# Will this change to a Trainium2 kernel pass its check?

The kernel runs 3 model parts in a row (loftr, citri, dsdec) on the 8 cores of one Trainium2 chip. It is written with Tile and Bass and kept as a source tree under src/, which a build step joins into one file. The check builds it, runs it in the instruction-level simulator with the race detector on, and compares the outputs with a reference. The source before the change passes.

## The change

~~~diff
--- a/src/citri/down.py
+++ b/src/citri/down.py
@@ -49,21 +49,22 @@
             nc.vector.tensor_scalar(a.psend[:, o, :], out, bias, None, OP.add).then_inc(k.dve, 1)
     late = sum(o >= 5 for o in blocks)
     return n._replace(pe=n.pe + len(blocks), act=n.act + len(blocks) - late, dve=n.dve + late)
+OWN = (6, 5)
 def own(k, n, blocks):
     for o in blocks:
-        out = k.a.f32(6 + o // 4)[:, o % 4 * 128:o % 4 * 128 + 128]
+        out = k.a.f32(OWN[o // 4])[:, o % 4 * 128:o % 4 * 128 + 128]
         product(k, out, ((block(k.a.wdown, i, o), k.a.hid2[:, i, 0, 0:128]) for i in range(8)), start=o % 4 == 0, stop=False, shared=True)
     return n
-def parts(k, n):
+def parts(k, n, h):
+    a = k.a
     k.nc.tensor.wait_ge(k.pair.parts, HALF)
-    for h in range(2):
-        k.nc.tensor.matmul(k.a.f32(6 + h), k.a.ident[:], k.a.precv[:, 4 * h:4 * h + 4, :], start=False, stop=True, skip_group_check=True).then_inc(k.pe, 1)
-    return n._replace(pe=n.pe + 2)
-def gated(k, n, h, pe):
+    k.nc.tensor.matmul(a.f32(OWN[h]), a.ident[:], a.precv[:, 4 * h:4 * h + 4, :], start=False, stop=True, skip_group_check=True).then_inc(k.pe, 1)
+    return n._replace(pe=n.pe + 1)
+def gated(k, n, blocks, pe):
     a = k.a
     k.nc.vector.wait_ge(k.pe, pe)
-    for o in range(4 * h, 4 * h + 4):
-        src = a.f32(6 + h)[:, o % 4 * 128:o % 4 * 128 + 128]
+    for o in blocks:
+        src = a.f32(OWN[o // 4])[:, o % 4 * 128:o % 4 * 128 + 128]
         k.nc.vector.scalar_tensor_tensor(a.y1T[:, o, :], src, a.gl[:, 2, o:o + 1], a.y0o[:, o % 4, :], OP.mult, OP.add).then_inc(k.dve, 1)
-    return n._replace(dve=n.dve + 4)
+    return n._replace(dve=n.dve + len(blocks))
 
--- a/src/citri/out.py
+++ b/src/citri/out.py
@@ -1,7 +1,7 @@
 def turn(k, n, dve, mark):
     nc, a = k.nc, k.a
+    nc.tensor.wait_ge(k.dve, dve)
     for b in range(8):
-        nc.tensor.wait_ge(k.dve, dve - 7 + max(b, 4))
         ins = nc.tensor.transpose(a.bf(6)[:, b * 128:b * 128 + 128], a.y1T[:, b, :], a.ident[:])
     ins.then_inc(k.pe, 1)
     nc.scalar.wait_ge(k.pe, n.pe + 1)
--- a/src/citri/plan.py
+++ b/src/citri/plan.py
@@ -3,6 +3,6 @@
     "ones10 vc2 diag wdown vr3 vc3 csb cs turn ub mu2 c2 c2q rs3 pat qs qpad whose "
 )
 PAIR = (
-    "brow pat y0o gb2 h3 h3p hid2 vc2 wup wdown wsq wuk ysb lat4 lat5 rot latT3 vc3 wq3 wkv wex "
+    "brow pat y0o gb2 h3 h3p hid2 vc2 wup wdown wsq wuk ysb latT3 vc3 wq3 wkv wex "
 )
 
--- a/src/common/kernel.py
+++ b/src/common/kernel.py
@@ -7,7 +7,7 @@
 RING = 8
 SMALL = "gains taps citri dsdec edge x0 x1 loftr keys values latent bdown"
 SECTIONS = "state dense pair gate attend project mlp final"
-MARKS = "taps begun norm3 state gate kvs qs mixs os hid3 pair y0 y0r y1r h3 parts rows1 y1 out0 out1 out2 out3"
+MARKS = "taps begun begun1 norm3 state gate kvs qs mixs os hid3 pair y0 y0r y1r h3 parts rows1 y1 out0 out1 out2 out3"
 ROWS = "y0 y1 fs"
 class Kernel:
     def __init__(self, tc, ins, outs):
--- a/src/dsdec/cache.py
+++ b/src/dsdec/cache.py
@@ -28,17 +28,16 @@
             copy(k.a.latT[first + i][:, 2 * h:2 * h + 2, :].rearrange("p c s -> p (c s)"), k.a.bf(pair[h])).then_inc(sem, 1)
     m = len(banks)
     return n._replace(act=n.act + (0 if alone else m), dve=n.dve + (len(halves) * m if alone else m))
-def latents(k, n, first, banks):
-    banks = [(x, y, (k.act, n.act + left), (k.dve, n.dve + left)) for x, y, left in banks]
+def latents(k, n, first, *banks):
     return copied(k, turned(k, n, first, banks), first, banks, n.pe)
-def rotary(k, n, banks):
+def rotary(k, n, i, bank, *free):
     nc, a = k.nc, k.a
     stream.wait(nc.tensor, k, ROT)
-    for i in range(3):
-        bank = a.bf(banks[i])
-        transposes.turn(k, banks[i], ((a.rot[:, 2 * i + b, j, :], b * 512 + j * 128) for b in range(2) for j in range(4))).then_inc(k.pe, 1)
-        engine, copy, sem = ((nc.scalar, nc.scalar.copy, k.act) if i == 1 else (nc.vector, nc.vector.tensor_copy, k.dve))
-        engine.wait_ge(k.pe, n.pe + i + 1)
-        copy(a.rotT[:, 2 * i:2 * i + 2, :].rearrange("p b s -> p (b s)"), bank[0:64, :]).then_inc(sem, 1)
-    return n._replace(pe=n.pe + 3, act=n.act + 1, dve=n.dve + 2)
+    for sem, value in free:
+        nc.tensor.wait_ge(sem, value)
+    transposes.turn(k, bank, ((a.rot[:, 2 * i + b, j, :], b * 512 + j * 128) for b in range(2) for j in range(4))).then_inc(k.pe, 1)
+    engine, copy, sem = ((nc.scalar, nc.scalar.copy, k.act) if i == 1 else (nc.vector, nc.vector.tensor_copy, k.dve))
+    engine.wait_ge(k.pe, n.pe + 1)
+    copy(a.rotT[:, 2 * i:2 * i + 2, :].rearrange("p b s -> p (b s)"), a.bf(bank)[0:64, :]).then_inc(sem, 1)
+    return n._replace(pe=n.pe + 1, act=n.act + (i == 1), dve=n.dve + (i != 1))
 
--- a/src/dsdec/latent.py
+++ b/src/dsdec/latent.py
@@ -15,11 +15,11 @@
     nc.vector.tensor_tensor(a.newg[:], lat, spread(a.vc3[:, VEC["g_c"]:VEC["g_c"] + 4], 2, 6), OP.mult).then_inc(k.dve, 1)
     nc.vector.tensor_copy(a.krt[:], a.bf(0)[0:64, 24:30]).then_inc(k.dve, 1)
     return n._replace(act=n.act + 1, dve=n.dve + 2)
-def sums(k, n):
+def sums(k, n, g):
     nc, a = k.nc, k.a
-    nc.tensor.wait_ge(k.act, n.act)
+    nc.tensor.wait_ge(k.act, g.act)
     product(k, a.f32(1)[:, 0:6], ((a.ones5[:], a.lsq[:, c * 6:c * 6 + 6]) for c in range(4))).then_inc(k.pe, 1)
-    nc.tensor.wait_ge(k.dve, n.dve)
+    nc.tensor.wait_ge(k.dve, g.dve)
     nc.tensor.matmul(a.f32(2)[0:64, 0:6], a.turn[:], a.krt[:], start=True, stop=True).then_inc(k.pe, 1)
     nc.scalar.wait_ge(k.pe, n.pe + 1)
     nc.scalar.activation(out=a.lrs[:], in_=a.f32(1)[:, 0:6], func=AF.Ln, bias=a.eps[:, 1:2]).then_inc(k.act, 1)
--- a/src/dsdec/load.py
+++ b/src/dsdec/load.py
@@ -13,12 +13,11 @@
     return stream.pieces((k.a.wq3[:], k.ins["dsdec_w_q"].rearrange("(b p) c -> p b c", p=128), ()))
 def latent(k):
     k.nc.sync.dma_start(out=k.a.wkv[:], in_=k.ins["dsdec_w_kv"].rearrange("(b p) c -> p b c", p=128)).then_inc(k.small.latent, 16)
-def second(k):
-    return [*(cache(k, b) for b in range(4, 6)), rotary(k)]
 def third(k):
-    return [*(values(k, b) for b in range(4)), (k.a.wo3[:], k.ins["dsdec_w_o"].rearrange("(b p) c -> p b c", p=128), ())]
+    return [*(cache(k, b) for b in range(4, 6)), rotary(k), *(values(k, b) for b in range(4))]
 def fourth(k):
-    return [*stream.pieces(columns_of(k, k.a.wgate, "gate")), *stream.pieces(columns_of(k, k.a.wupg, "up")), *down(k)]
+    o = k.a.wo3[:], k.ins["dsdec_w_o"].rearrange("(b p) c -> p b c", p=128), ()
+    return [o, *stream.pieces(columns_of(k, k.a.wgate, "gate")), *stream.pieces(columns_of(k, k.a.wupg, "up")), *down(k)]
 def down(k):
     w = k.ins["dsdec_w_down"].rearrange("(r i) c -> i r c", r=8)
     t = k.a.wdown3[:].rearrange("p (r o) c -> p r o c", o=3)
--- a/src/dsdec/plan.py
+++ b/src/dsdec/plan.py
@@ -1,10 +1,10 @@
 LAT, WUK, WQ, ROT, WUV, WO, WGATE, WUP, WDOWN = (2, 7, 14, 15, 24, 25), 22, 17, 26, 27, 31, 32, 36, 40
 GATE = (
-    "ident eps e2r sq sqb vc2 gl wex wuk x3f x3 x3q r3 r3c ones10 wq3 wkv qn qr turn wukT rot rotT lat4 lat5 latT4 latT5 wuv0 wuv1 wuv2 wuv3 wo3 wdown hid2 precv y0o y1T "
+    "ident eps e2r sq sqb vc2 gl wex wuk x3f x3 x3q r3 r3c ones10 wq3 wkv qn qr turn wukT rot rotT lat4 lat5 latT4 latT5 wuv0 wuv1 wuv2 wuv3 wdown hid2 "
 )
 ATTEND = (
-    "ones5 ident eps qall qpad kvall latn lsq newg lrs vc3 krt turn latT0 latT1 latT2 latT3 latT4 latT5 rotT newT P smx sown snew dg PT whose pn PTn lat0 lat1 lat2 lat3 lat4 lat5 ctxT wuv0 wuv1 wuv2 "
-    "wuv3 wgate wupg wdown3 fall "
+    "wdown hid2 precv gl y0o y1T ones5 ident eps qall qpad kvall latn lsq newg lrs vc3 krt turn latT0 latT1 latT2 latT3 latT4 latT5 rotT newT P smx sown snew dg PT whose pn PTn lat0 lat1 lat2 lat3 lat4 lat5 ctxT wuv0 wuv1 wuv2 "
+    "wuv3 wo3 wgate wupg wdown3 fall "
 )
 PROJECT = (
     "ones5 wo3 mixall "
--- a/src/dsdec/scores.py
+++ b/src/dsdec/scores.py
@@ -1,6 +1,6 @@
 from src.common.gemm import product
 from src.common.ops import AX, OP
-BANKS, NEW = (4, 6), 5
+BANKS, NEW = (4, 7), 3
 def pack(k, n):
     for h, (copy, sem) in enumerate(((k.nc.vector.tensor_copy, k.dve), (k.nc.scalar.copy, k.act))):
         src = k.a.qall[:].rearrange("p r (c h) b -> p h c b r", h=2)[:, h]
--- a/src/schedule.py
+++ b/src/schedule.py
@@ -126,7 +126,6 @@
         stream.behind(k, 1)
         stream.run(k, plan2.WSQ, [load2.squeeze(k), load3.keys(k), load2.excite(k)])
         load3.latent(k)
-        stream.run(k, plan3.LAT[4], load3.second(k))
         n = up.run(k, n, False, free=[before - 3 + b for b in range(4)], between=down.rows(k, n, before))
         n = cache.copied(k, n._replace(pe=n.pe + 1), 3, two, pe)
         n = gate.sums(k, n, k.mark.gate)
@@ -139,57 +138,59 @@
     return n
 def third(k, n):
     a = k.a
-    with section(k, "gate", "01234567", plan3.GATE, ("kvs", 1, "kvs"), ("qs", 2, "qs y1r")):
+    with section(k, "gate", "0123456", plan3.GATE, ("kvs", 1, "kvs"), ("qs", 2, "qs")):
         stream.behind(k, 2)
-        stream.run(k, plan3.WUV, load3.third(k))
+        stream.run(k, plan3.LAT[4], load3.third(k))
         t = cache.turn_keys(k, n, 5)
         n = gate.excite(k, t, lambda n: cache.copy_keys(k, n, 5, t.pe))
         n = down.own(k, n, range(4))
         n = gate.forward(k, n)
         n = q = query3.project(k, n)
         n = query3.absorb(k, n, q, k.mark.qs, k.mark.kvs)
-        n = w = down.parts(k, down.own(k, n, range(4, 8)))
-        n = down.gated(k, n, 0, w.pe - 1)
-        k.nc.tensor.wait_ge(k.mark.qs, 2)
-        k.nc.tensor.wait_ge(k.mark.kvs, 1)
-        n = cache.rotary(k, n, (1, 2, 3))
-        n = g = down.gated(k, n, 1, w.pe)
-        n = cache.latents(k, n, 4, ((4, 0, 0), (5, 1, 0)))
-        n = out2.turn(k, n, g.dve, k.mark.y1r)
+        n = r = cache.rotary(k, n, 0, 2)
+        n = cache.rotary(k, n, 1, 0, (k.act, q.act))
+        n = cache.latents(k, n, 4, (5, 1, (k.mark.qs, 2), (k.mark.qs, 2)))
+        n = cache.latents(k, n, 5, (3, 2, (k.mark.kvs, 1), (k.dve, r.dve)))
+        n = cache.rotary(k, n, 2, 4)
         close(k, n, "gate")
     return n
 def fourth(k, n):
-    with section(k, "attend", "01234567", plan3.ATTEND, ("mixs", 1, "mixs")):
+    with section(k, "attend", "01234567", plan3.ATTEND, ("mixs", 1, "mixs"), ("begun1", 1, "y1r")):
+        k.nc.gpsimd.nop().then_inc(k.mark.begun1, 1)
         stream.behind(k, 3)
-        stream.run(k, plan3.WGATE, load3.fourth(k))
+        stream.run(k, plan3.WO, load3.fourth(k))
         t = latent.turn(k, n)
         n = p = scores.pack(k, t)
         n = final.blank(k, n)
         n = vectors.pad(k, vectors.pad(k, n, k.a.wgate), k.a.wupg)
+        n = y = down.parts(k, down.own(k, n, range(4, 6)), 0)
+        n = down.gated(k, n, range(2), y.pe)
         n = g = latent.gains(k, n, t.pe)
+        n = down.gated(k, n, range(2, 4), y.pe)
         k.nc.tensor.wait_ge(k.act, p.act)
         k.nc.tensor.wait_ge(k.dve, p.dve)
         n = scores.past(k, n, 0, range(2))
-        n = key = latent.sums(k, n)
+        n = key = latent.sums(k, n, g)
         n = u = scores.past(k, n, 0, range(2, 5))
         n = weights.maximum(k, n, 0, u.pe)
         n = scores.new(k, n, key.dve)
         n = b = weights.bias(k, n, 0)
         n = e = weights.powers(k, n, 0, b.dve)
         n = v = scores.past(k, n, 1, range(5))
+        n = y = down.parts(k, down.own(k, n, range(6, 8)), 1)
         n = f = weights.factors(k, n, 0, e.act)
         n = c = weights.turn(k, n, 0, f.dve)
         n = weights.maximum(k, n, 1, v.pe)
         n = b = weights.bias(k, n, 1)
         n = x = latent.back(k, n, key.dve)
-        consts.warm(k, 7, 8)
+        n = y = down.gated(k, n, range(4, 8), y.pe)
         n = e = weights.powers(k, n, 1, b.dve)
+        n = out2.turn(k, n, y.dve, k.mark.y1r)
         n = context.context(k, n, 0, (0, 1), ((k.act, c.act), (k.dve, x.dve)))
         n = f = weights.factors(k, n, 1, e.act)
         n = c = weights.turn(k, n, 1, f.dve)
         n = context.context(k, n, 0, (2, 3), ())
         n = context.context(k, n, 1, range(4), ((k.dve, c.dve),))
-        consts.warm(k, 7, 4)
         n = context.copies(k, n, n.pe)
         n = context.mix(k, n, k.mark.mixs)
         consts.warm(k, 3, 24)
@@ -210,20 +211,20 @@
     n = third(k, n)
     query3.scatter(k)
     stream.release(k)
+    n = fourth(k, n)
     with solo(k, "rows1", k.y1[:, :], a.y1r[:]):
         rows.send(k, (out2.places(k, k.y1), k.far.y1, k.sent.y1, ((k.mark.y1r, 1),)))
         k.nc.gpsimd.nop().then_inc(k.mark.rows1, 1)
     k.tc.no_sync_barrier()
-    n = fourth(k, n)
-    with solo(k, "y0", k.y0[:, :], a.y0r[:]):
-        rows.landed(k, k.y0, k.far.y0, pieces[0], out.places(k, k.y0), k.own.y0, (k.mark.y0r, 1), k.mark.y0)
-    rows.store(k, k.y0[:, :], k.outs[0][:, :])
     oproj3.gather_mix(k)
     with section(k, "project", "34", plan3.PROJECT, ("os", 1, "os")):
         n = oproj3.oproj(k, n, k.mark.os)
         consts.warm(k, 3, 32)
         close(k, n, "project")
-    oproj3.gather_o(k)
+    with solo(k, "y0", k.y0[:, :], a.y0r[:]):
+        rows.landed(k, k.y0, k.far.y0, pieces[0], out.places(k, k.y0), k.own.y0, (k.mark.y0r, 1), k.mark.y0)
+    sent = oproj3.gather_o(k)
+    rows.store(k, k.y0[:, :], k.outs[0][:, :], sent)
     with section(k, "mlp", "2356", plan3.MLP, ("hid3", 1, "hid3")):
         consts.warm(k, 6, 16)
         n = mlp3.norm(k, n)
~~~

## Review

The diff moves part of the y1 work (own for blocks 4 to 7, parts, gated and out2.turn) from third to fourth in src/schedule.py and adds a mark begun1. This read asks in which order sections and streams stand around lines 126 to 179 of src/schedule.py.

~~~text
$ cat -n src/schedule.py | sed -n '100,179p'
100	                return out.copy(k, out.turn(k, n), n.pe + 2, (0,))
101	            if i == 1:
102	                return cache.turned(k, n, 2, one)
103	            if i == 2:
104	                n = cache.copied(k, n, 2, one, pe[1], alone=True, halves=(0,))
105	                two.append((7, 6, (k.act, 0), (k.dve, n.dve)))
106	                return n
107	            k.nc.scalar.wait_ge(k.act, n.act)
108	            k.nc.scalar.nop().then_inc(k.mark.norm3, 1)
109	            k.nc.scalar.preload_act_table_set("gelu_apprx_tanh_and_others")
110	            return out.copy(k, cache.turned(k, n, 3, two), pe[0] + 2, (1, 2))
111	        n = norm2.run(k, n, c, fill)
112	        k.nc.vector.wait_ge(k.dve, n.dve)
113	        k.nc.vector.nop().then_inc(k.mark.h3, 1)
114	        h3 = n.dve
115	        n = cache.copied(k, n, 2, one, pe[1], alone=True, halves=(1,))
116	        k.nc.scalar.wait_ge(k.act, n.act)
117	        k.nc.scalar.nop().then_inc(k.mark.y0r, 1)
118	        close(k, n, "dense")
119	    k.tc.no_sync_barrier()
120	    return n, h3, pe[3], two
121	def half(k, n, dve, pe, two):
122	    with section(k, "pair", "012367", plan2.PAIR, ("gate", 3, "e2s psend", "45")):
123	        n = up.run(k, n, True, dve)
124	        n = vectors.gains(k, n, k.a.wq3, 0, 384, *(stream.landed(k, plan3.WQ + i) for i in range(stream.PIECES)))
125	        before = n.act
126	        stream.behind(k, 1)
127	        stream.run(k, plan2.WSQ, [load2.squeeze(k), load3.keys(k), load2.excite(k)])
128	        load3.latent(k)
129	        stream.run(k, plan3.LAT[4], load3.second(k))
130	        n = up.run(k, n, False, free=[before - 3 + b for b in range(4)], between=down.rows(k, n, before))
131	        n = cache.copied(k, n._replace(pe=n.pe + 1), 3, two, pe)
132	        n = gate.sums(k, n, k.mark.gate)
133	        m, act = n, n.act
134	        n = down.partial(k, n, range(1), act)
135	        n = gate.squeeze(k, n, k.mark.gate)
136	        n = vectors.gains(k, n, k.a.wkv, 0, 72, (k.small.latent, 16))
137	        n = down.partial(k, n, range(1, 8), act)
138	        close(k, n, "pair")
139	    return n
140	def third(k, n):
141	    a = k.a
142	    with section(k, "gate", "01234567", plan3.GATE, ("kvs", 1, "kvs"), ("qs", 2, "qs y1r")):
143	        stream.behind(k, 2)
144	        stream.run(k, plan3.WUV, load3.third(k))
145	        t = cache.turn_keys(k, n, 5)
146	        n = gate.excite(k, t, lambda n: cache.copy_keys(k, n, 5, t.pe))
147	        n = down.own(k, n, range(4))
148	        n = gate.forward(k, n)
149	        n = q = query3.project(k, n)
150	        n = query3.absorb(k, n, q, k.mark.qs, k.mark.kvs)
151	        n = w = down.parts(k, down.own(k, n, range(4, 8)))
152	        n = down.gated(k, n, 0, w.pe - 1)
153	        k.nc.tensor.wait_ge(k.mark.qs, 2)
154	        k.nc.tensor.wait_ge(k.mark.kvs, 1)
155	        n = cache.rotary(k, n, (1, 2, 3))
156	        n = g = down.gated(k, n, 1, w.pe)
157	        n = cache.latents(k, n, 4, ((4, 0, 0), (5, 1, 0)))
158	        n = out2.turn(k, n, g.dve, k.mark.y1r)
159	        close(k, n, "gate")
160	    return n
161	def fourth(k, n):
162	    with section(k, "attend", "01234567", plan3.ATTEND, ("mixs", 1, "mixs")):
163	        stream.behind(k, 3)
164	        stream.run(k, plan3.WGATE, load3.fourth(k))
165	        t = latent.turn(k, n)
166	        n = p = scores.pack(k, t)
167	        n = final.blank(k, n)
168	        n = vectors.pad(k, vectors.pad(k, n, k.a.wgate), k.a.wupg)
169	        n = g = latent.gains(k, n, t.pe)
170	        k.nc.tensor.wait_ge(k.act, p.act)
171	        k.nc.tensor.wait_ge(k.dve, p.dve)
172	        n = scores.past(k, n, 0, range(2))
173	        n = key = latent.sums(k, n)
174	        n = u = scores.past(k, n, 0, range(2, 5))
175	        n = weights.maximum(k, n, 0, u.pe)
176	        n = scores.new(k, n, key.dve)
177	        n = b = weights.bias(k, n, 0)
178	        n = e = weights.powers(k, n, 0, b.dve)
179	        n = v = scores.past(k, n, 1, range(5))
~~~

These lines show gate listing bank string 01234567, the tiles qs and y1r handed over together at mark qs, and second() streaming at plan3.LAT[4] inside pair. This read, following fourth onward, asks where the rest of fourth, run and the releases stand.

~~~text
$ cat -n src/schedule.py | sed -n '180,258p'
180	        n = f = weights.factors(k, n, 0, e.act)
181	        n = c = weights.turn(k, n, 0, f.dve)
182	        n = weights.maximum(k, n, 1, v.pe)
183	        n = b = weights.bias(k, n, 1)
184	        n = x = latent.back(k, n, key.dve)
185	        consts.warm(k, 7, 8)
186	        n = e = weights.powers(k, n, 1, b.dve)
187	        n = context.context(k, n, 0, (0, 1), ((k.act, c.act), (k.dve, x.dve)))
188	        n = f = weights.factors(k, n, 1, e.act)
189	        n = c = weights.turn(k, n, 1, f.dve)
190	        n = context.context(k, n, 0, (2, 3), ())
191	        n = context.context(k, n, 1, range(4), ((k.dve, c.dve),))
192	        consts.warm(k, 7, 4)
193	        n = context.copies(k, n, n.pe)
194	        n = context.mix(k, n, k.mark.mixs)
195	        consts.warm(k, 3, 24)
196	        close(k, n, "attend")
197	    return n
198	def run(k):
199	    a = k.a
200	    pieces = [len(rows.sends(places[0])) for places in (out.places(k, k.y0), out2.places(k, k.y1))]
201	    n = first(k)
202	    state.gather(k)
203	    n, *two = second(k, n)
204	    pair.norm(k, lambda arm: rows.arm_sends(k, arm, out.places(k, k.y0), k.far.y0, k.sent.y0, ((k.mark.y0r, 1),)), k.y0[:, :], a.y0r[:])
205	    stream.release(k)
206	    n = half(k, n, *two)
207	    gate.gather(k)
208	    stream.release(k)
209	    pair.parts(k, n)
210	    n = third(k, n)
211	    query3.scatter(k)
212	    stream.release(k)
213	    with solo(k, "rows1", k.y1[:, :], a.y1r[:]):
214	        rows.send(k, (out2.places(k, k.y1), k.far.y1, k.sent.y1, ((k.mark.y1r, 1),)))
215	        k.nc.gpsimd.nop().then_inc(k.mark.rows1, 1)
216	    k.tc.no_sync_barrier()
217	    n = fourth(k, n)
218	    with solo(k, "y0", k.y0[:, :], a.y0r[:]):
219	        rows.landed(k, k.y0, k.far.y0, pieces[0], out.places(k, k.y0), k.own.y0, (k.mark.y0r, 1), k.mark.y0)
220	    rows.store(k, k.y0[:, :], k.outs[0][:, :])
221	    oproj3.gather_mix(k)
222	    with section(k, "project", "34", plan3.PROJECT, ("os", 1, "os")):
223	        n = oproj3.oproj(k, n, k.mark.os)
224	        consts.warm(k, 3, 32)
225	        close(k, n, "project")
226	    oproj3.gather_o(k)
227	    with section(k, "mlp", "2356", plan3.MLP, ("hid3", 1, "hid3")):
228	        consts.warm(k, 6, 16)
229	        n = mlp3.norm(k, n)
230	        n = mlp3.gate(k, n, k.mark.hid3)
231	        consts.warm(k, 6, 24)
232	        close(k, n, "mlp")
233	    with solo(k, "y1", k.y1[:, :], a.y1r[:]):
234	        rows.landed(k, k.y1, k.far.y1, pieces[1], out2.places(k, k.y1), k.own.y1, (k.mark.y1r, 1), k.mark.y1)
235	    sent = mlp3.gather_hidden(k)
236	    rows.store(k, k.y1[:, :], k.outs[1][:, :], sent)
237	    with section(k, "final", "01234", plan3.FINAL, *((f"out{q}", 1, f"y2r{q}") for q in range(4))):
238	        n = d = down3.down(k, n)
239	        final.send(k, d, [(sent, count, rows.FEW) for sent, count in zip((k.sent.y0, k.sent.y1), pieces)])
240	        k.nc.gpsimd.wait_ge(k.sent.pair, 48)
241	        consts.warm(k, 1, 30)
242	        n = final.total(k, n)
243	        close(k, n, "final")
244	    for q in range(4):
245	        k.nc.scalar.dma_start(out=k.outs[2][:, q * 512:q * 512 + 512], in_=k.a.y2r[q][:])
~~~

GATE in src/dsdec/plan.py, which the gate section passes, lists wdown, hid2, precv and the rest; the diff moves precv, y0o, y1T and wo3 to ATTEND, and adds wdown and hid2 there while GATE keeps them. This grep asks where section, close and the plans' names are defined and used, so that the tile lifetimes can be followed.

~~~text
$ grep -rnE 'def (section|close|solo|release|behind|run|wait|landed|f32|bf)\b|^(PAIR|GATE|ATTEND|BANKS|NEW)\b|begun|lat4|lat5' src
src/citri/norm.py:4:def run(k, n, pe, fill):
src/citri/plan.py:5:PAIR = (
src/citri/plan.py:6:    "brow pat y0o gb2 h3 h3p hid2 vc2 wup wdown wsq wuk ysb lat4 lat5 rot latT3 vc3 wq3 wkv wex "
src/citri/conv.py:4:BANKS = (0, 1, 7)
src/citri/conv.py:24:def run(k, n, ready):
src/citri/up.py:7:def run(k, n, own, dve=0, free=(), between=None):
src/schedule.py:58:    def wait(n):
src/schedule.py:64:    with section(k, "dense", "4567", plan1.DENSE + plan2.DENSE, ("begun", 1, "h3 y0r"), ("norm3", 1, "wup", "0123")):
src/schedule.py:95:        k.nc.gpsimd.nop().then_inc(k.mark.begun, 1)
src/schedule.py:198:def run(k):
src/common/arena.py:3:BANKS = 8
src/common/arena.py:101:    def f32(self, i):
src/common/arena.py:103:    def bf(self, i):
src/common/sections.py:2:def section(k, name, banks, names, *ready):
src/common/sections.py:5:def solo(k, mark, *tensors):
src/common/sections.py:7:def close(k, n, name):
src/common/stream.py:2:def run(k, first, loads):
src/common/stream.py:15:def landed(k, i):
src/common/stream.py:17:def wait(engine, k, i, count=1):
src/common/stream.py:20:def release(k):
src/common/stream.py:24:def behind(k, i):
src/common/rows.py:21:def landed(k, every, far, count, places, own, ready, mark):
src/common/kernel.py:10:MARKS = "taps begun norm3 state gate kvs qs mixs os hid3 pair y0 y0r y1r h3 parts rows1 y1 out0 out1 out2 out3"
src/loftr/oproj.py:16:def run(k, n, dve):
src/build.py:179:    order, begun = [], set()
src/build.py:182:        begun.add(name)
src/build.py:185:            if x not in begun and (x in m.strong or not any(needs(x, y, set()) for y in begun - set(order))):
src/build.py:190:        if name not in begun:
src/dsdec/plan.py:2:GATE = (
src/dsdec/plan.py:3:    "ident eps e2r sq sqb vc2 gl wex wuk x3f x3 x3q r3 r3c ones10 wq3 wkv qn qr turn wukT rot rotT lat4 lat5 latT4 latT5 wuv0 wuv1 wuv2 wuv3 wo3 wdown hid2 precv y0o y1T "
src/dsdec/plan.py:5:ATTEND = (
src/dsdec/plan.py:6:    "ones5 ident eps qall qpad kvall latn lsq newg lrs vc3 krt turn latT0 latT1 latT2 latT3 latT4 latT5 rotT newT P smx sown snew dg PT whose pn PTn lat0 lat1 lat2 lat3 lat4 lat5 ctxT wuv0 wuv1 wuv2 "
src/dsdec/scores.py:3:BANKS, NEW = (4, 6), 5
~~~

The greps show section and solo at src/common/sections.py lines 2 and 5, stream.run at src/common/stream.py line 2, and BANKS with f32 and bf in src/common/arena.py. Names come from plan lists, so this read of src/common/arena.py asks how tiles get their offsets.

~~~text
$ cat -n src/common/arena.py | sed -n '1,80p'
1	from src.common.ops import BF, F32
2	BASE, END = 16640, 229344
3	BANKS = 8
4	def lay(base, *items):
5	    out = {}
6	    for name, shape, dtype in items:
7	        size = 4 if dtype == F32 else 2
8	        for n in shape[1:]:
9	            size *= n
10	        out[name] = (base, shape, dtype)
11	        base += -(-size // 32) * 32
12	    return out, base
13	CONST = [
14	    ("ident", [128, 128], BF), ("ones5", [128, 128], BF), ("ones10", [128, 128], BF), ("ones11", [128, 128], BF),
15	    ("e0", [128, 184], BF), ("edge", [128, 4], F32), ("eps", [128, 4], F32), ("brow", [128, 4, 512], BF),
16	    ("vr1", [8, 128], BF), ("vr1b", [20, 128], BF), ("vc1", [128, 28], F32), ("vr2", [88, 128], BF), ("vr2b", [57, 128], BF), ("vc2", [128, 145], F32),
17	    ("vr3", [36, 128], BF), ("vc3", [128, 36], F32), ("turn", [64, 64], BF),
18	    ("whose", [96, 2, 6], BF), ("cs", [64, 2], F32), ("csb", [64, 2], BF),
19	]
20	ACT1 = [
21	    ("x", [128, 2, 512], BF), ("xh", [128, 2, 512], BF), ("st1", [128, 2, 6], F32), ("mv1", [128, 2, 2], F32), ("rs1", [128, 2], F32),
22	    ("hT", [128, 4, 192], BF), ("neg", [128, 2, 512], F32), ("ek", [128, 2, 512], BF), ("kk", [128, 2, 512], BF), ("vv", [128, 2, 4, 129], BF),
23	    ("ssend", [128, 4, 65], BF), ("sall", [128, 8, 260], BF), ("sn", [128, 4, 128], BF), ("sd", [128, 4, 128], BF),
24	    ("qT", [128, 4, 184], BF), ("mixT", [128, 4, 184], BF), ("x1b", [128, 4, 184], BF), ("c1", [128, 4, 184], BF), ("c1q", [128, 4, 184], BF),
25	    ("mu1", [128, 184], F32), ("rs2", [128, 184], F32), ("h2", [128, 4, 185], BF), ("gb1", [128, 8], F32), ("hid1", [128, 8, 184], BF),
26	]
27	KEEP = [("y0c", [128, 4, 184], BF), ("y0o", [128, 4, 128], BF), ("y0r", [128, 2, 512], BF)]
28	ACT2 = [
29	    ("ub", [128, 8, 128], BF), ("c2", [128, 8, 128], BF), ("c2q", [128, 8, 128], BF), ("mu2", [128, 128], F32), ("rs3", [128, 128], F32),
30	    ("h3", [128, 8, 129], BF), ("gb2", [128, 8], F32), ("h3p", [128, 8, 129], BF),
31	    ("hid2", [128, 8, 2, 132], BF), ("pat", [128, 14], BF), ("precv", [128, 8, 128], BF), ("ysb", [128, 8], BF),
32	    ("e2s", [128, 121], BF), ("e2r", [128, 8, 121], BF), ("sq", [128, 4], F32), ("sqb", [128, 1], BF), ("gl", [128, 3, 8], F32),
33	    ("y1T", [128, 8, 128], BF), ("y1r", [128, 1024], BF),
34	]
35	ACT3 = [
36	    ("x3f", [128, 8, 48], F32), ("x3", [128, 8, 48], BF), ("x3q", [128, 8, 48], BF), ("r3", [128, 48], F32), ("r3c", [48, 1], F32),
37	    ("qn", [128, 2, 48], BF), ("qr", [64, 2, 48], BF), ("qs", [128, 8, 10, 6], BF), ("qall", [128, 8, 10, 6], BF), ("qpad", [128, 5, 6, 32], BF),
38	    ("kvs", [48, 72], BF), ("kvall", [6, 8, 72], BF), ("latn", [6, 512], BF), ("lsq", [128, 24], BF), ("newg", [128, 4, 6], F32), ("lrs", [128, 6], F32), ("krt", [64, 6], BF),
39	    ("newT", [128, 5, 6], BF), ("P", [96, 2, 512], BF), ("smx", [96, 2, 6], F32), ("sown", [96, 2, 3], F32), ("snew", [96, 2], F32), ("dg", [96, 2, 96], BF), ("PT", [128, 2, 4, 96], BF), ("pn", [96, 2, 6], BF), ("PTn", [6, 2, 96], BF), ("ctxT", [128, 4, 96], BF),
40	    ("y2T", [128, 16, 48], BF), *((f"y2r{q}", [48, 512], BF) for q in range(4)), ("rotT", [64, 6, 512], BF),
41	]
42	PSEND = [("psend", [128, 8, 128], BF)]
43	ACT3B = [
44	    ("mixs", [128, 16, 6], BF), ("mixall", [128, 8, 96], BF), ("os", [128, 2, 48], BF), ("oall", [128, 8, 96], BF),
45	    ("xn", [128, 16, 48], F32), ("xnq", [128, 16, 48], BF), ("xg2", [128, 16, 48], BF), ("r4", [128, 48], F32),
46	    ("gt", [128, 3, 48], F32), ("tt", [128, 3, 48], F32), ("ut", [128, 3, 48], F32), ("hid3", [128, 3, 48], BF), ("fs", [128, 96], BF),
47	]
48	W1 = [("wk", [128, 4, 512], BF), ("wv", [128, 4, 512], BF), ("wq", [128, 4, 512], BF), ("wo", [128, 4, 512], BF)]
49	W1B = [("wdown", [128, 8, 1024], BF)]
50	W1C = [("wupg", [128, 16, 384], BF)]
51	W2 = [("wmup", [128, 4, 1024], BF), ("wmdown", [128, 8, 512], BF)]
52	W2B = [(f"wuv{b}", [128, 2048], BF) for b in range(4)]
53	W3 = [("wup", [128, 8, 1024], BF)]
54	W3B = [("wgate", [128, 16, 384], BF), ("hidall", [128, 8, 144], BF), ("fall", [128, 8, 96], BF)]
55	W4 = [(f"latT{b}", [128, 4, 512], BF) for b in range(3)]
56	DIAG = [("diag", [128, 8, 11, 128], BF)]
57	DIAGB = [*((f"latT{b}", [128, 4, 512], BF) for b in range(3, 6)), ("wo3", [128, 16, 256], BF)]
58	LATE = [("wdown3", [128, 24, 256], BF)]
59	OWN = [("wq3", [128, 16, 384], BF), ("wsq", [128, 8, 128], BF), ("wex", [128, 1024], BF), *((f"lat{b}", [128, 4, 512], BF) for b in range(6)),
60	       ("rot", [128, 6, 4, 64], BF),
61	       ("wkv", [128, 16, 72], BF), ("wuk", [128, 4, 2, 128], BF), ("wukT", [128, 2, 512], BF)]
62	def plan():
63	    spots, marks = {}, {}
64	    def put(mark, base, items, room=None):
65	        got, end = lay(base, *items)
66	        assert room is None or end <= base + room, (mark, end - base, room)
67	        spots.update(got)
68	        marks[mark] = end
69	        return end
70	    a = put("const", BASE, CONST)
71	    b = max(put("act1", a, ACT1), put("act3", a, ACT3))
72	    c = put("keep", b, KEEP)
73	    d = put("act2", c, ACT2)
74	    put("psend", spots["c2"][0], PSEND, 2048)
75	    put("act3b", c, ACT3B, 12832)
76	    e = put("w1", d, W1)
77	    put("w1b", d, W1B, e - d)
78	    put("w1c", d, W1C, e - d)
79	    f = put("w2", e, W2)
80	    put("w2b", e, W2B, f - e)
~~~

src/common/sections.py and src/common/stream.py were named by the last grep as homes of section, close, run, wait, landed and release. This grep of src/common/sections.py by pattern asks how the marks and waits are formed.

~~~text
$ grep -rnE '^(def|from|import| +[a-z@*].*|[a-zA-Z@_]+.*)$' src/common/sections.py
1:CLOSERS = 4
2:def section(k, name, banks, names, *ready):
3:    done = {(getattr(k.fin, name), CLOSERS): k.a.pick(names, banks)} | {(getattr(k.mark, m), value): k.a.pick(*what) for m, value, *what in ready}
4:    return k.tc.tile_critical(name=name, done=done)
5:def solo(k, mark, *tensors):
6:    return k.tc.tile_critical(name=mark, done={(getattr(k.mark, mark), 1): list(tensors)})
7:def close(k, n, name):
8:    for engine, sem, count in ((k.nc.tensor, k.pe, n.pe), (k.nc.scalar, k.act, n.act), (k.nc.vector, k.dve, n.dve), (k.nc.gpsimd, k.pool, n.pool)):
9:        engine.wait_ge(sem, count)
10:        engine.nop().then_inc(getattr(k.fin, name), 1)
~~~

src/common/stream.py holds run, wait, landed, release and behind, which carry the moved loads plan3.LAT[4] and plan3.WO. This read asks how a stream index maps to a semaphore, a ring slot and a queue, and which marks a load waits on.

~~~text
$ cat -n src/common/stream.py | sed -n '1,50p'
1	from src.common.kernel import RING
2	def run(k, first, loads):
3	    sp = k.nc.sync
4	    for i, (out, src, credits) in enumerate(loads, first):
5	        if i >= RING:
6	            sp.wait_ge(k.ring[i % RING], 16 * (i // RING))
7	        for sem, value in credits:
8	            sp.wait_ge(sem, value)
9	        sp.dma_start(out=out, in_=src).then_inc(k.ring[i % RING], 16)
10	PIECES = 4
11	def pieces(load):
12	    out, src, credits = load
13	    m = out.shape[1] // PIECES
14	    return [(out[:, i * m:i * m + m], src[:, i * m:i * m + m], () if i else credits) for i in range(PIECES)]
15	def landed(k, i):
16	    return k.ring[i % RING], 16 * (i // RING + 1)
17	def wait(engine, k, i, count=1):
18	    for j in range(count):
19	        engine.wait_ge(*landed(k, i + j))
20	def release(k):
21	    k.tc.no_sync_barrier()
22	    k.nc.gpsimd.nop().then_inc(k.go, 1)
23	    k.tc.no_sync_barrier()
24	def behind(k, i):
25	    k.nc.sync.wait_ge(k.go, i)
~~~

Lines 76 to 78 of src/common/arena.py put wdown (W1B) and wupg (W1C) both at base d, while the changed ATTEND section reads wdown and streams wupg; sections.py line 3 passes a.pick lists. This read asks how pick, the remaining placements of put and the bank accessors f32 and bf treat overlapping names.

~~~text
$ cat -n src/common/arena.py | sed -n '80,135p'
80	    put("w2b", e, W2B, f - e)
81	    h = put("w3", f, W3)
82	    put("w3b", f, W3B, h - f)
83	    f = put("w4", h, W4)
84	    g = put("diag", f, DIAG)
85	    put("diagb", f, DIAGB, g - f)
86	    put("own", g, OWN)
87	    put("late", g, LATE, 12288)
88	    return spots, marks
89	class Arena:
90	    def __init__(self, nc):
91	        spots, marks = plan()
92	        0 and print({k: v - BASE for k, v in marks.items()}, "room", END - BASE)
93	        self.slab = nc.alloc_sbuf_tensor("slab", [128, (END - BASE) // 2 - 64], BF)
94	        for name, (offset, shape, dtype) in spots.items():
95	            setattr(self, name, nc.alloc_sbuf_tensor_at(name, shape, dtype, offset=offset))
96	        self.lat, self.latT, self.wuv = ([getattr(self, f"{name}{b}") for b in range(count)] for name, count in (("lat", 6), ("latT", 6), ("wuv", 4)))
97	        self.y2r = [getattr(self, f"y2r{q}") for q in range(4)]
98	        self.bank = [nc.alloc_psum_tensor(f"bank{i}", [128, 512], F32) for i in range(BANKS)]
99	    def pick(self, names, banks=""):
100	        return [getattr(self, n)[:] for n in names.split()] + [self.bank[int(b)][:] for b in banks]
101	    def f32(self, i):
102	        return self.bank[i][:]
103	    def bf(self, i):
104	        return self.bank[i][:].bitcast(BF)
~~~

Lines 95 and 99 of src/common/arena.py show fixed offsets and plain name lists without an overlap check, so wdown and wupg share bytes from d. Hazards: wupg load or pad over wdown, final.blank over hid2, bank reuse, begun1. Which lines write wupg, wgate and fall?

~~~text
$ grep -rnE 'wupg|wdown\b|columns_of|def (pad|blank|down|own|partial)\b|a\.fall|a\.fs\b|behind\(' src
src/citri/down.py:22:            ins = nc.tensor.matmul(out[o], block(a.wdown, i, o), a.hid2[:, i, :, NEXT.start:SUM + 1:2], start=False, stop=i == 7, skip_group_check=True)
src/citri/down.py:36:def partial(k, n, blocks, act):
src/citri/down.py:42:        product(k, out, ((block(a.wdown, i, o), a.hid2[:, i, 1, 0:128]) for i in range(8))).then_inc(k.pe, 1)
src/citri/down.py:52:def own(k, n, blocks):
src/citri/down.py:55:        product(k, out, ((block(k.a.wdown, i, o), k.a.hid2[:, i, 0, 0:128]) for i in range(8)), start=o % 4 == 0, stop=False, shared=True)
src/citri/plan.py:3:    "ones10 vc2 diag wdown vr3 vc3 csb cs turn ub mu2 c2 c2q rs3 pat qs qpad whose "
src/citri/plan.py:6:    "brow pat y0o gb2 h3 h3p hid2 vc2 wup wdown wsq wuk ysb lat4 lat5 rot latT3 vc3 wq3 wkv wex "
src/citri/load.py:5:def down(k, o):
src/citri/load.py:6:    return k.a.wdown[:], k.ins["citri_w_down0"].rearrange("(b p) c -> p b c", p=128), ((k.pe, o),)
src/schedule.py:126:        stream.behind(k, 1)
src/schedule.py:143:        stream.behind(k, 2)
src/schedule.py:163:        stream.behind(k, 3)
src/schedule.py:168:        n = vectors.pad(k, vectors.pad(k, n, k.a.wgate), k.a.wupg)
src/common/arena.py:49:W1B = [("wdown", [128, 8, 1024], BF)]
src/common/arena.py:50:W1C = [("wupg", [128, 16, 384], BF)]
src/common/stream.py:24:def behind(k, i):
src/loftr/mlp.py:44:def down(k, n):
src/loftr/state.py:4:def blank(k, n):
src/dsdec/down.py:4:def down(k, n):
src/dsdec/down.py:13:    nc.vector.tensor_copy(a.fs[:], a.f32(4)[:, 0:96]).then_inc(k.dve, 1)
src/dsdec/final.py:4:def blank(k, n):
src/dsdec/final.py:5:    k.nc.gpsimd.memset(k.a.fall[:], 0.0).then_inc(k.pool, 1)
src/dsdec/final.py:8:    places = [[(k.a.fall[:, r, :], k.a.fs[:])] for r in range(8)]
src/dsdec/final.py:12:    o = a.fall[:].rearrange("p r (i t) -> p (r i) t", i=2)
src/dsdec/final.py:14:    nc.vector.tensor_tensor(a.y2T[:, 0:2, :], a.fs[:].rearrange("p (i t) -> p i t", i=2), a.xn[:, 0:2, :], OP.add).then_inc(k.dve, 1)
src/dsdec/mlp.py:27:    for w, load, bank in ((a.wgate, WGATE, 2), (a.wupg, WUP, 3)):
src/dsdec/plan.py:3:    "ident eps e2r sq sqb vc2 gl wex wuk x3f x3 x3q r3 r3c ones10 wq3 wkv qn qr turn wukT rot rotT lat4 lat5 latT4 latT5 wuv0 wuv1 wuv2 wuv3 wo3 wdown hid2 precv y0o y1T "
src/dsdec/plan.py:7:    "wuv3 wgate wupg wdown3 fall "
src/dsdec/plan.py:13:    "ones5 oall x3 xn xnq vc3 xg2 ones11 eps r4 wgate wupg gt ut tt "
src/dsdec/vectors.py:27:def blank(k, n):
src/dsdec/vectors.py:37:def pad(k, n, w):
src/dsdec/load.py:4:def columns_of(k, tile, name):
src/dsdec/load.py:21:    return [*stream.pieces(columns_of(k, k.a.wgate, "gate")), *stream.pieces(columns_of(k, k.a.wupg, "up")), *down(k)]
src/dsdec/load.py:22:def down(k):
~~~

The grep shows dsdec/load.py line 21 streaming wgate, wupg and down in fourth, vectors.pad at vectors.py line 37, and final.blank writing fall with a Pool memset, so hid2 is clear of it. This read of src/dsdec/load.py asks which credits the wupg load carries against wdown reads.

~~~text
$ cat -n src/dsdec/load.py | sed -n '1,34p'
1	from src.common import stream
2	def cache(k, b):
3	    return k.a.lat[b][:], k.ins["dsdec_lat_past"][b].rearrange("(p j) c -> p j c", p=128), ()
4	def columns_of(k, tile, name):
5	    return tile[:, :, 0:352], k.ins["dsdec_w_" + name].rearrange("(b p) c -> p b c", p=128), ()
6	def values(k, b):
7	    return k.a.wuv[b][:], k.ins["dsdec_w_uv"].rearrange("(b p) h e -> p b (h e)", p=128)[:, b], ()
8	def keys(k):
9	    return k.a.wuk[:], k.ins["dsdec_w_uk"].rearrange("(b p) h e -> p b h e", p=128), ()
10	def rotary(k):
11	    return k.a.rot[:], k.ins["dsdec_rot_past"].rearrange("b (p j) c -> p b j c", p=128), ()
12	def queries(k):
13	    return stream.pieces((k.a.wq3[:], k.ins["dsdec_w_q"].rearrange("(b p) c -> p b c", p=128), ()))
14	def latent(k):
15	    k.nc.sync.dma_start(out=k.a.wkv[:], in_=k.ins["dsdec_w_kv"].rearrange("(b p) c -> p b c", p=128)).then_inc(k.small.latent, 16)
16	def second(k):
17	    return [*(cache(k, b) for b in range(4, 6)), rotary(k)]
18	def third(k):
19	    return [*(values(k, b) for b in range(4)), (k.a.wo3[:], k.ins["dsdec_w_o"].rearrange("(b p) c -> p b c", p=128), ())]
20	def fourth(k):
21	    return [*stream.pieces(columns_of(k, k.a.wgate, "gate")), *stream.pieces(columns_of(k, k.a.wupg, "up")), *down(k)]
22	def down(k):
23	    w = k.ins["dsdec_w_down"].rearrange("(r i) c -> i r c", r=8)
24	    t = k.a.wdown3[:].rearrange("p (r o) c -> p r o c", o=3)
25	    return [*((t[:, :, o, :], w[128 * o:128 * o + 128], ()) for o in range(2)), (t[0:96, :, 2, :], w[256:352], ())]
~~~

Lines 5, 20 and 21 of src/dsdec/load.py carry empty credits for wgate and wupg, so neither load names a wait on wdown reads. This read of src/dsdec/vectors.py, from the pad hunk context in fourth, asks which engine pads wupg and behind which waits, ahead of down.own reading wdown.

~~~text
$ cat -n src/dsdec/vectors.py | sed -n '20,50p'
20	    nc.vector.tensor_copy(a.cs[:], a.csb[:]).then_inc(k.dve, 1)
21	    nc.vector.wait_ge(k.dve, n.dve + 1)
22	    nc.vector.wait_ge(k.pool, n.pool + 3)
23	    nc.vector.tensor_scalar(a.turn[:], a.turn[:], a.cs[:, 1:2], None, OP.mult).then_inc(k.dve, 1)
24	    nc.vector.wait_ge(k.dve, n.dve + 2)
25	    nc.vector.scalar_tensor_tensor(a.turn[:], a.ident[0:64, 0:64], a.cs[:, 0:1], a.turn[:], OP.mult, OP.add).then_inc(k.dve, 1)
26	    return n._replace(dve=n.dve + 3, pool=n.pool + 3)
27	def blank(k, n):
28	    a = k.a
29	    for t in (a.qs[:], a.qpad[:]):
30	        k.nc.gpsimd.memset(t, 0.0).then_inc(k.pool, 1)
31	    k.nc.vector.memset(a.whose[:], 0.0).then_inc(k.dve, 1)
32	    k.nc.vector.wait_ge(k.dve, n.dve + 1)
33	    for t in range(2):
34	        for i in range(3):
35	            k.nc.vector.memset(a.whose[32 * i:32 * i + 32, t, 3 * t + i:3 * t + i + 1], 1.0).then_inc(k.dve, 1)
36	    return n._replace(dve=n.dve + 7, pool=n.pool + 2)
37	def pad(k, n, w):
38	    k.nc.gpsimd.memset(w[:, :, 352:384], 0.0).then_inc(k.pool, 1)
39	    return n._replace(pool=n.pool + 1)
40	def gains(k, n, w, first, width, *ready):
41	    v, g = k.nc.vector, k.a.vc3[:, first:first + 16]
42	    for sem, value in ready:
43	        v.wait_ge(sem, value)
44	    for i in range(8, 16):
45	        v.tensor_scalar(w[:, i, 0:width], w[:, i, 0:width], g[:, i:i + 1], None, OP.mult).then_inc(k.dve, 1)
46	    for i in range(8):
47	        v.wait_ge(k.dve, n.dve + i + 1)
48	        v.scalar_tensor_tensor(w[:, i, 0:width], w[:, i, 0:width], g[:, i:i + 1], w[:, i + 8, 0:width], OP.mult, OP.add).then_inc(k.dve, 1)
49	    return n._replace(dve=n.dve + 16)
~~~

Lines 38 and 39 of src/dsdec/vectors.py show pad as a Pool memset of columns 352 to 384 of wupg with no wait of its own, so nothing there awaits the PE reads of wdown. This grep asks how the library reports such an overlap: as a race, or as a stale read.

~~~text
$ grep -rnE '([Rr]ace (detect|condition)|[Dd]ata race|uninitialized|stale|overlapping tensor|reads? .*(unwritten|another tensor))' lib/concourse
(library or docs, not printed)
~~~

This read of src/citri/down.py, from the diff's own and parts, asks whether PE or Pool is made to wait before wdown is read.

~~~text
$ cat -n src/citri/down.py | sed -n '1,69p'
1	from src.citri.config import NEXT, SUM, VEC
2	from src.citri.pair import HALF
3	from src.citri.plan import WDOWN
4	from src.common import stream
5	from src.common.gemm import block, product
6	from src.common.ops import AF, OP
7	W, BANK = 14, 5
8	def begin(k, n):
9	    a = k.a
10	    k.nc.gpsimd.memset(a.pat[:, 0:6], 1.0).then_inc(k.pool, 1)
11	    k.nc.gpsimd.memset(a.pat[:, 6:7], 128.0).then_inc(k.pool, 1)
12	    k.nc.gpsimd.memset(a.pat[:, 7:14], 0.0).then_inc(k.pool, 1)
13	    return n._replace(pool=n.pool + 3)
14	def bias(k):
15	    k.nc.sync.dma_start(out=k.a.brow[0:1, 0:2, :].rearrange("o i c -> o (i c)"), in_=k.ins["citri_b_down0"].rearrange("(o c) -> o c", o=1)).then_inc(k.small.bdown, 16)
16	def rows(k, n, act):
17	    nc, a = k.nc, k.a
18	    out = [a.f32(BANK)[:, o * W:o * W + W] for o in range(8)]
19	    def piece(i):
20	        nc.tensor.wait_ge(k.act, act + i + 1)
21	        for o in range(8):
22	            ins = nc.tensor.matmul(out[o], block(a.wdown, i, o), a.hid2[:, i, :, NEXT.start:SUM + 1:2], start=False, stop=i == 7, skip_group_check=True)
23	        return ins
24	    def between(o):
25	        if o == 0:
26	            stream.wait(nc.tensor, k, WDOWN)
27	            nc.tensor.wait_ge(k.small.bdown, 16)
28	            for i in range(8):
29	                nc.tensor.matmul(out[i], a.brow[:, i // 4, i % 4 * 128:i % 4 * 128 + 128], a.pat[:], start=i == 0, stop=False, skip_group_check=True)
30	        elif o > 1:
31	            piece(o - 2)
32	        if o == 7:
33	            piece(6)
34	            piece(7).then_inc(k.pe, 1)
35	    return between
36	def partial(k, n, blocks, act):
37	    nc, a = k.nc, k.a
38	    for i, o in enumerate(blocks):
39	        out = a.f32(o % 4)[:, 0:128]
40	        if o >= 4:
41	            nc.tensor.wait_ge(k.act, act + o - 3)
42	        product(k, out, ((block(a.wdown, i, o), a.hid2[:, i, 1, 0:128]) for i in range(8))).then_inc(k.pe, 1)
43	        at = VEC["b_down"] + o
44	        bias = a.vc2[:, at:at + 1]
45	        (nc.scalar if o < 5 else nc.vector).wait_ge(k.pe, n.pe + i + 1)
46	        if o < 5:
47	            nc.scalar.activation(out=a.psend[:, o, :], in_=out, func=AF.Identity, bias=bias).then_inc(k.act, 1)
48	        else:
49	            nc.vector.tensor_scalar(a.psend[:, o, :], out, bias, None, OP.add).then_inc(k.dve, 1)
50	    late = sum(o >= 5 for o in blocks)
51	    return n._replace(pe=n.pe + len(blocks), act=n.act + len(blocks) - late, dve=n.dve + late)
52	def own(k, n, blocks):
53	    for o in blocks:
54	        out = k.a.f32(6 + o // 4)[:, o % 4 * 128:o % 4 * 128 + 128]
55	        product(k, out, ((block(k.a.wdown, i, o), k.a.hid2[:, i, 0, 0:128]) for i in range(8)), start=o % 4 == 0, stop=False, shared=True)
56	    return n
57	def parts(k, n):
58	    k.nc.tensor.wait_ge(k.pair.parts, HALF)
59	    for h in range(2):
60	        k.nc.tensor.matmul(k.a.f32(6 + h), k.a.ident[:], k.a.precv[:, 4 * h:4 * h + 4, :], start=False, stop=True, skip_group_check=True).then_inc(k.pe, 1)
61	    return n._replace(pe=n.pe + 2)
62	def gated(k, n, h, pe):
63	    a = k.a
64	    k.nc.vector.wait_ge(k.pe, pe)
65	    for o in range(4 * h, 4 * h + 4):
66	        src = a.f32(6 + h)[:, o % 4 * 128:o % 4 * 128 + 128]
67	        k.nc.vector.scalar_tensor_tensor(a.y1T[:, o, :], src, a.gl[:, 2, o:o + 1], a.y0o[:, o % 4, :], OP.mult, OP.add).then_inc(k.dve, 1)
68	    return n._replace(dve=n.dve + 4)
~~~

src/citri/down.py lines 52 to 56 show own without a wait of its own or an increment, so its wdown reads were guarded by section order before. The bytes overlap (block i=0, o=5 spans 1280 to 1536; pad row 1 spans 1472 to 1536). How does the check report the changed kernel?

## Verdict

1. The change moves down.own for blocks 4 to 7 from gate to attend, so PE reads wdown there.
2. src/common/arena.py lines 49, 50, 77 and 78 place wdown (16384 bytes per partition) and wupg (12288) both at base d; lines 95 and 99 add no overlap check.
3. Before, those reads stood in the gate section, ahead of its close, where each of four engines waits for its own count, PE for k.pe, and adds one to fin.gate (sections.py 7-10); section hands gate's tiles over at a fin.gate of 4 (line 3), and attend's SP loads also stand behind k.go (stream.py 20-25).
4. Now attend has vectors.pad before own, a Pool memset of wupg columns 352 to 384 without a wait of its own (vectors.py 37-39), and SP loads wupg with empty credits (load.py 4-5, 20-21 and the diff). Apart from credits, stream.run itself waits for earlier loads in the ring alone (stream.py 5-8). own has no wait of its own and no increment (down.py 52-56).
5. Block (0, 5) of wdown is bytes 1280 to 1536 from d; pad row 1 is 1472 to 1536. Load row 1 is 768 to 1472 and covers block (0, 4), 1024 to 1280. Nothing read orders these writes with the PE reads. This likely fires.
6. final.blank writes fall (final.py 5), not hid2: closed. Open: banks 5, 6 and 3 against weights and context, whose lines were not read; begun1 with rows1; the wo3 load. They weigh less than step 5. The overlap is likely reported as a race before any stale read.

Forecast: data race.

## The check

~~~text
tile_stack_loftr_citri_dsdec.py: 49 modules, 1737 lines
E   concourse.bass_interp.WorkerRaceCondition: Worker process crashed during simulation: 1 (exit code 1), 2 (exit code 1), 3 (exit code 1), 4 (exit code 1), 7 (exit code 1)
E   Worker 1 raised bass_rust.RaceCondition: Single-core race (core 0)
E   READ(timed_kernel/wdown_211) without proper synchronization with prior op WRITE(timed_kernel/wupg_212) that updates ring4 to 80, but this READ only waited on ring4 >= 48. The prior op is SDMA packets on HWDGE queue of SP (qSPDynamicHW) engines 0,1,2,3,4,5,6,7,8,9,10,11,12,13,14,15 (#63 on engine 0).
E   Prior Instruction I-4625 :  SP DMACopy wait:S[fin_gate]>=4 out=[dt.bfloat16@timed_kernel/wupg_212_set:[[6144, 128], [384, 4], [1, 352]]] in=[dt.bfloat16@dsdec_w_up_set:[[352, 128], [45056, 4], [1, 352]]] queue=qSPDynamicHW mode=Copy oob_is_err=True cce_op=AluOpType.bypass single_packet=False ant_dge_precooked=True  update:S[ring4]+=16 layer=timed_kernel
E   Current Instruction I-4648 :  PE Matmult out=[dt.float32@bank5_set:[[512, 128], [1, 128]]] in=[dt.bfloat16@timed_kernel/hid2_182_set:[[2112, 128], [1, 128]], dt.bfloat16@timed_kernel/wdown_211_set+512:[[8192, 128], [1, 128]]] start_tensor_calc=True stop_tensor_calc=False tile_size=(128, 128) tile_position=(0, 0)  layer=timed_kernel
E   Prior WRITE AP: PhysicalAccessPattern(ap=[[6144, 128], [384, 4], [1, 352]], offset=0, dtype=dt.bfloat16, dynamic_ap_info=None, memref='timed_kernel/wupg_212', memsetref='timed_kernel/wupg_212_set', shape_register=None, bass_ap=None)
E   Current READ AP: PhysicalAccessPattern(ap=[[8192, 128], [1, 128]], offset=512, dtype=dt.bfloat16, dynamic_ap_info=None, memref='timed_kernel/wdown_211', memsetref='timed_kernel/wdown_211_set', shape_register=None, bass_ap=None)
E   Shadow view of prior WRITE:1559
E   Shadow view of current READ:1162
E   Prior Instruction Traceback:
E     File "test_sim_stack_loftr_citri_dsdec.py", line 1161, in test_tile_stack_loftr_citri_dsdec
E       _rtest()
E     File "test_sim_stack_loftr_citri_dsdec.py", line 867, in test_tile_stack_loftr_citri_dsdec
E       _ret = tile_stack_loftr_citri_dsdec_kernel(tc, ins, outs)
E     File "src/main.py:9, in tile_stack_loftr_citri_dsdec_kernel
E       schedule__run(common_kernel__Kernel(tc, ins, outs))
E     File "src/schedule.py:214, in schedule__run
E       n = schedule__fourth(k, n)
E     File "src/schedule.py:161, in schedule__fourth
E       common_stream__run(k, dsdec_plan__WO, dsdec_load__fourth(k))
E     File "src/common/stream.py:9, in common_stream__run
E       sp.dma_start(out=out, in_=src).then_inc(k.ring[i % common_kernel__RING], 16)
E   Current Instruction Traceback:
E     File "test_sim_stack_loftr_citri_dsdec.py", line 1161, in test_tile_stack_loftr_citri_dsdec
E       _rtest()
E     File "test_sim_stack_loftr_citri_dsdec.py", line 867, in test_tile_stack_loftr_citri_dsdec
E       _ret = tile_stack_loftr_citri_dsdec_kernel(tc, ins, outs)
E     File "src/main.py:9, in tile_stack_loftr_citri_dsdec_kernel
E       schedule__run(common_kernel__Kernel(tc, ins, outs))
E     File "src/schedule.py:214, in schedule__run
E       n = schedule__fourth(k, n)
E     File "src/schedule.py:166, in schedule__fourth
E       n = y = citri_down__parts(k, citri_down__own(k, n, range(4, 6)), 0)
E     File "src/citri/down.py:56, in citri_down__own
E       common_gemm__product(k, out, ((common_gemm__block(k.a.wdown, i, o), k.a.hid2[:, i, 0, 0:128]) for i in range(8)), start=o % 4 == 0, stop=False, shared=True)
E     File "src/common/gemm.py:6, in common_gemm__product
E       ins = k.nc.tensor.matmul(out, w, x, start=start and i == 0, stop=stop and i == len(pieces) - 1, skip_group_check=shared)
E   caused by RuntimeError: in instruction I-4648: OpDebugInfo(OpDebugInfoData { op_name: None, tensorizer_id: None, filename: Some("tile_stack_loftr_citri_dsdec.py"), lineno: Some(172), bass_funcname: Some("common_gemm__product"), kernel_name: Some("test_tile_stack_loftr_citri_dsdec:timed_kernel"), 
E   (The other workers' errors are in this exception's `raised`, and on stderr.)
1 failed
~~~

## Finding the cause

The check reports a race: PE reads wdown in own(range(4, 6)) while an SP load writes wupg with ring4, unordered. A cure would keep the banks, so this grep asks which banks the dsdec functions of attend use, next to banks 5, 6 and 3.

~~~text
$ grep -rnE 'a\.f32\(|a\.bf\(|BANKS|NEW\b|f32\(|\.bank\b' src/dsdec
src/dsdec/latent.py:12:    nc.scalar.activation(out=a.lsq[:], in_=a.bf(0)[:, 0:24], func=AF.Square).then_inc(k.act, 1)
src/dsdec/latent.py:14:    lat = a.bf(0)[:, 0:24].rearrange("p (c b) -> p c b", c=4)
src/dsdec/latent.py:16:    nc.vector.tensor_copy(a.krt[:], a.bf(0)[0:64, 24:30]).then_inc(k.dve, 1)
src/dsdec/latent.py:21:    product(k, a.f32(1)[:, 0:6], ((a.ones5[:], a.lsq[:, c * 6:c * 6 + 6]) for c in range(4))).then_inc(k.pe, 1)
src/dsdec/latent.py:23:    nc.tensor.matmul(a.f32(2)[0:64, 0:6], a.turn[:], a.krt[:], start=True, stop=True).then_inc(k.pe, 1)
src/dsdec/latent.py:25:    nc.scalar.activation(out=a.lrs[:], in_=a.f32(1)[:, 0:6], func=AF.Ln, bias=a.eps[:, 1:2]).then_inc(k.act, 1)
src/dsdec/latent.py:29:    nc.vector.tensor_copy(a.newT[0:64, 4, :], a.f32(2)[0:64, 0:6]).then_inc(k.dve, 1)
src/dsdec/latent.py:37:    k.nc.vector.tensor_copy(k.a.latn[:], k.a.bf(3)[0:6, 0:512]).then_inc(k.dve, 1)
src/dsdec/down.py:10:        ins = product(k, a.f32(4)[:, i * 48:i * 48 + 48], ((block(a.wdown3, 3 * r + o, i)[0:p], a.hidall[0:p, r, o * 48:o * 48 + 48]) for r, o, p in rows))
src/dsdec/down.py:13:    nc.vector.tensor_copy(a.fs[:], a.f32(4)[:, 0:96]).then_inc(k.dve, 1)
src/dsdec/query.py:7:    q, r = a.f32(1)[:, 0:96], a.f32(2)[0:64, 0:96]
src/dsdec/query.py:20:    product(k, a.f32(4)[:, 0:48], ((a.ones10[:], a.x3q[:, b, :]) for b in range(8))).then_inc(k.pe, 1)
src/dsdec/query.py:21:    product(k, a.f32(0)[0:48, 0:1], ((a.x3q[:, b, :], a.ones10[:, 0:1]) for b in range(8))).then_inc(k.pe, 1)
src/dsdec/query.py:23:    for i, (out, src, m) in enumerate(((a.r3[:], a.f32(4)[:, 0:48], 128), (a.r3c[:], a.f32(0)[0:48, 0:1], 48))):
src/dsdec/query.py:38:            ins = nc.tensor.matmul(a.f32(5)[:, at:at + 48], a.wukT[:, h, c * 128:c * 128 + 128], a.qn[:, h, :], start=True, stop=True)
src/dsdec/query.py:41:    nc.tensor.matmul(a.f32(1)[0:64, 0:96], a.turn[:], a.qr[:].rearrange("p h t -> p (h t)"), start=True, stop=True).then_inc(k.pe, 1)
src/dsdec/query.py:43:    kv = a.f32(3)[0:48, 0:72]
src/dsdec/query.py:49:        src = a.f32(bank)[0:m, 0:48 * count].rearrange("p (i s b) -> p i s b", i=count, s=8)
src/dsdec/final.py:24:        copy(a.y2r[q][:], a.bf(q)[0:48, 0:512]).then_inc(getattr(k.mark, f"out{q}"), 1)
src/dsdec/mlp.py:18:    product(k, a.f32(5)[:, 0:48], ((a.ones11[:], a.xnq[:, b, :], *[(k.act, n.act + b // 8 + 1)] * (b % 8 == 0)) for b in range(16))).then_inc(k.pe, 1)
src/dsdec/mlp.py:20:    nc.scalar.activation(out=a.r4[:], in_=a.f32(5)[:, 0:48], func=AF.Ln, bias=a.eps[:, 1:2]).then_inc(k.act, 1)
src/dsdec/mlp.py:31:            ins = product(k, a.f32(bank)[:, o * 48:o * 48 + 48], ((block(w, i, o), a.xg2[:, i, :], *ready[i]) for i in range(16)))
src/dsdec/mlp.py:36:        nc.vector.tensor_tensor(out[:], a.f32(bank)[:, 0:144].rearrange("p (o t) -> p o t", o=3), spread(a.r4[:], 1, 3), OP.mult).then_inc(k.dve, 1)
src/dsdec/weights.py:15:    bank = a.f32(2 + t)
src/dsdec/cache.py:10:    k.nc.vector.tensor_copy(k.a.wukT[:].rearrange("p h c -> p (h c)"), k.a.bf(bank)).then_inc(k.dve, 1)
src/dsdec/cache.py:28:            copy(k.a.latT[first + i][:, 2 * h:2 * h + 2, :].rearrange("p c s -> p (c s)"), k.a.bf(pair[h])).then_inc(sem, 1)
src/dsdec/cache.py:41:    copy(a.rotT[:, 2 * i:2 * i + 2, :].rearrange("p b s -> p (b s)"), a.bf(bank)[0:64, :]).then_inc(sem, 1)
src/dsdec/scores.py:3:BANKS, NEW = (4, 7), 3
src/dsdec/scores.py:10:    return k.a.f32(BANKS[t])[0:96, :]
src/dsdec/scores.py:30:        ins = product(k, a.f32(NEW)[0:96, s], pieces)
src/dsdec/scores.py:34:    nc.vector.tensor_tensor(a.sown[:], a.f32(NEW)[0:96, 0:6].rearrange("p (t i) -> p t i", t=2), own, OP.mult).then_inc(k.dve, 1)
src/dsdec/context.py:10:        bank = a.f32(c // 2)
src/dsdec/context.py:24:        copy(k.a.ctxT[:, 2 * h:2 * h + 2, :].rearrange("p c n -> p (c n)"), k.a.f32(h)[:, 0:192]).then_inc(sem, 1)
src/dsdec/context.py:33:        ins = product(k, a.f32(2)[:, h * 6:h * 6 + 6], ((a.wuv[c][:, h * 128:h * 128 + 128], a.ctxT[:, c, h:96:16]) for c in range(4)))
src/dsdec/context.py:36:    nc.vector.tensor_copy(a.mixs[:].rearrange("p h b -> p (h b)"), a.f32(2)[:, 0:96]).then_inc(mark, 1)
src/dsdec/oproj.py:10:        ins = product(k, a.f32(4)[:, i * 48:i * 48 + 48], ((block(a.wo3, h, i), a.mixall[:, :, h * 6:h * 6 + 6]) for h in range(16)))
src/dsdec/oproj.py:13:    nc.vector.tensor_copy(a.os[:].rearrange("p i t -> p (i t)"), a.f32(4)[:, 0:96]).then_inc(mark, 1)
~~~

The grep shows weights line 15 using bank 2+t, latent line 37 and scores.NEW both on bank 3, context on banks c//2 and 2, and no dsdec line of attend on 5 or 6 by literal. This read of src/dsdec/latent.py asks which wait guards bank 3 before back writes it.

~~~text
$ cat -n src/dsdec/latent.py | sed -n '1,40p'
1	from src.common.gemm import product
2	from src.common.ops import AF, OP, spread
3	from src.common import transposes
4	from src.dsdec.config import VEC
5	def turn(k, n):
6	    kv = k.a.kvall[:].rearrange("b r c -> b (r c)")
7	    transposes.turn(k, 0, ((kv[:, c * 128:min(c * 128 + 128, 576)], c * 6) for c in range(5))).then_inc(k.pe, 1)
8	    return n._replace(pe=n.pe + 1)
9	def gains(k, n, pe):
10	    nc, a = k.nc, k.a
11	    nc.scalar.wait_ge(k.pe, pe)
12	    nc.scalar.activation(out=a.lsq[:], in_=a.bf(0)[:, 0:24], func=AF.Square).then_inc(k.act, 1)
13	    nc.vector.wait_ge(k.act, n.act + 1)
14	    lat = a.bf(0)[:, 0:24].rearrange("p (c b) -> p c b", c=4)
15	    nc.vector.tensor_tensor(a.newg[:], lat, spread(a.vc3[:, VEC["g_c"]:VEC["g_c"] + 4], 2, 6), OP.mult).then_inc(k.dve, 1)
16	    nc.vector.tensor_copy(a.krt[:], a.bf(0)[0:64, 24:30]).then_inc(k.dve, 1)
17	    return n._replace(act=n.act + 1, dve=n.dve + 2)
18	def sums(k, n, g):
19	    nc, a = k.nc, k.a
20	    nc.tensor.wait_ge(k.act, g.act)
21	    product(k, a.f32(1)[:, 0:6], ((a.ones5[:], a.lsq[:, c * 6:c * 6 + 6]) for c in range(4))).then_inc(k.pe, 1)
22	    nc.tensor.wait_ge(k.dve, g.dve)
23	    nc.tensor.matmul(a.f32(2)[0:64, 0:6], a.turn[:], a.krt[:], start=True, stop=True).then_inc(k.pe, 1)
24	    nc.scalar.wait_ge(k.pe, n.pe + 1)
25	    nc.scalar.activation(out=a.lrs[:], in_=a.f32(1)[:, 0:6], func=AF.Ln, bias=a.eps[:, 1:2]).then_inc(k.act, 1)
26	    nc.scalar.wait_ge(k.act, n.act + 1)
27	    nc.scalar.activation(out=a.lrs[:], in_=a.lrs[:], func=AF.Exp, scale=-0.5).then_inc(k.act, 1)
28	    nc.vector.wait_ge(k.pe, n.pe + 2)
29	    nc.vector.tensor_copy(a.newT[0:64, 4, :], a.f32(2)[0:64, 0:6]).then_inc(k.dve, 1)
30	    nc.vector.wait_ge(k.act, n.act + 2)
31	    nc.vector.tensor_tensor(a.newT[:, 0:4, :], a.newg[:], spread(a.lrs[:], 1, 4), OP.mult).then_inc(k.dve, 1)
32	    return n._replace(pe=n.pe + 2, act=n.act + 2, dve=n.dve + 2)
33	def back(k, n, dve):
34	    k.nc.tensor.wait_ge(k.dve, dve)
35	    transposes.turn(k, 3, ((k.a.newT[:, c, :], c * 128) for c in range(4))).then_inc(k.pe, 1)
36	    k.nc.vector.wait_ge(k.pe, n.pe + 1)
37	    k.nc.vector.tensor_copy(k.a.latn[:], k.a.bf(3)[0:6, 0:512]).then_inc(k.dve, 1)
38	    return n._replace(pe=n.pe + 1, dve=n.dve + 1)
~~~

latent.py line 34 waits for key.dve before bank 3, and the PE waits of weights likely cover the rest. A cure moves the wupg pad behind a PE count on Pool, so this grep asks which dsdec lines use Pool or its count.

~~~text
$ grep -rnE 'gpsimd|k\.pool|n\.pool|pool=' src/dsdec
src/dsdec/final.py:5:    k.nc.gpsimd.memset(k.a.fall[:], 0.0).then_inc(k.pool, 1)
src/dsdec/final.py:6:    return n._replace(pool=n.pool + 1)
src/dsdec/vectors.py:14:    nc.gpsimd.memset(a.turn[:], 0.0).then_inc(k.pool, 1)
src/dsdec/vectors.py:16:        nc.gpsimd.wait_ge(k.pool, n.pool + i + 1)
src/dsdec/vectors.py:17:        nc.gpsimd.affine_select(out=a.turn[:], in_=a.turn[:], compare_op=OP.not_equal, fill=fill, base=base, pattern=[[1, 64]],
src/dsdec/vectors.py:18:                                channel_multiplier=-1).then_inc(k.pool, 1)
src/dsdec/vectors.py:22:    nc.vector.wait_ge(k.pool, n.pool + 3)
src/dsdec/vectors.py:26:    return n._replace(dve=n.dve + 3, pool=n.pool + 3)
src/dsdec/vectors.py:30:        k.nc.gpsimd.memset(t, 0.0).then_inc(k.pool, 1)
src/dsdec/vectors.py:36:    return n._replace(dve=n.dve + 7, pool=n.pool + 2)
src/dsdec/vectors.py:38:    k.nc.gpsimd.memset(w[:, :, 352:384], 0.0).then_inc(k.pool, 1)
src/dsdec/vectors.py:39:    return n._replace(pool=n.pool + 1)
~~~

The pad and stream lines to be edited stand in fourth of src/schedule.py, which src/ now holds in changed form. This read asks for their exact text, and for the place where parts for half 1 follows own(range(6, 8)).

~~~text
$ cat -n src/schedule.py | sed -n '139,200p'
139	def third(k, n):
140	    a = k.a
141	    with section(k, "gate", "0123456", plan3.GATE, ("kvs", 1, "kvs"), ("qs", 2, "qs")):
142	        stream.behind(k, 2)
143	        stream.run(k, plan3.LAT[4], load3.third(k))
144	        t = cache.turn_keys(k, n, 5)
145	        n = gate.excite(k, t, lambda n: cache.copy_keys(k, n, 5, t.pe))
146	        n = down.own(k, n, range(4))
147	        n = gate.forward(k, n)
148	        n = q = query3.project(k, n)
149	        n = query3.absorb(k, n, q, k.mark.qs, k.mark.kvs)
150	        n = r = cache.rotary(k, n, 0, 2)
151	        n = cache.rotary(k, n, 1, 0, (k.act, q.act))
152	        n = cache.latents(k, n, 4, (5, 1, (k.mark.qs, 2), (k.mark.qs, 2)))
153	        n = cache.latents(k, n, 5, (3, 2, (k.mark.kvs, 1), (k.dve, r.dve)))
154	        n = cache.rotary(k, n, 2, 4)
155	        close(k, n, "gate")
156	    return n
157	def fourth(k, n):
158	    with section(k, "attend", "01234567", plan3.ATTEND, ("mixs", 1, "mixs"), ("begun1", 1, "y1r")):
159	        k.nc.gpsimd.nop().then_inc(k.mark.begun1, 1)
160	        stream.behind(k, 3)
161	        stream.run(k, plan3.WO, load3.fourth(k))
162	        t = latent.turn(k, n)
163	        n = p = scores.pack(k, t)
164	        n = final.blank(k, n)
165	        n = vectors.pad(k, vectors.pad(k, n, k.a.wgate), k.a.wupg)
166	        n = y = down.parts(k, down.own(k, n, range(4, 6)), 0)
167	        n = down.gated(k, n, range(2), y.pe)
168	        n = g = latent.gains(k, n, t.pe)
169	        n = down.gated(k, n, range(2, 4), y.pe)
170	        k.nc.tensor.wait_ge(k.act, p.act)
171	        k.nc.tensor.wait_ge(k.dve, p.dve)
172	        n = scores.past(k, n, 0, range(2))
173	        n = key = latent.sums(k, n, g)
174	        n = u = scores.past(k, n, 0, range(2, 5))
175	        n = weights.maximum(k, n, 0, u.pe)
176	        n = scores.new(k, n, key.dve)
177	        n = b = weights.bias(k, n, 0)
178	        n = e = weights.powers(k, n, 0, b.dve)
179	        n = v = scores.past(k, n, 1, range(5))
180	        n = y = down.parts(k, down.own(k, n, range(6, 8)), 1)
181	        n = f = weights.factors(k, n, 0, e.act)
182	        n = c = weights.turn(k, n, 0, f.dve)
183	        n = weights.maximum(k, n, 1, v.pe)
184	        n = b = weights.bias(k, n, 1)
185	        n = x = latent.back(k, n, key.dve)
186	        n = y = down.gated(k, n, range(4, 8), y.pe)
187	        n = e = weights.powers(k, n, 1, b.dve)
188	        n = out2.turn(k, n, y.dve, k.mark.y1r)
189	        n = context.context(k, n, 0, (0, 1), ((k.act, c.act), (k.dve, x.dve)))
190	        n = f = weights.factors(k, n, 1, e.act)
191	        n = c = weights.turn(k, n, 1, f.dve)
192	        n = context.context(k, n, 0, (2, 3), ())
193	        n = context.context(k, n, 1, range(4), ((k.dve, c.dve),))
194	        n = context.copies(k, n, n.pe)
195	        n = context.mix(k, n, k.mark.mixs)
196	        consts.warm(k, 3, 24)
197	        close(k, n, "attend")
198	    return n
199	def run(k):
200	    a = k.a
~~~

Lines 161 and 165 start the wupg load and pad before own at 166 and 180; in src/dsdec, Pool serves final.blank, vectors.blank, turn and pad. This read of src/citri/out.py asks whether turn, called after gated at line 188, guards bank 6 and y1T.

~~~text
$ cat -n src/citri/out.py | sed -n '1,24p'
1	def turn(k, n, dve, mark):
2	    nc, a = k.nc, k.a
3	    nc.tensor.wait_ge(k.dve, dve)
4	    for b in range(8):
5	        ins = nc.tensor.transpose(a.bf(6)[:, b * 128:b * 128 + 128], a.y1T[:, b, :], a.ident[:])
6	    ins.then_inc(k.pe, 1)
7	    nc.scalar.wait_ge(k.pe, n.pe + 1)
8	    nc.scalar.copy(a.y1r[:], a.bf(6)).then_inc(mark, 1)
9	    return n._replace(pe=n.pe + 1)
10	def places(k, every):
11	    return [[(every[96 + 116 * r:212 + 116 * r, :], k.a.y1r[0:116, :]), (every[12 * r:12 * r + 12, :], k.a.y1r[116:128, :])] for r in range(8)]
~~~

out.py lines 3 to 9 show turn waiting for the last gated count before bank 6 is rewritten. The message names the wupg load; by the code the pad has the same gap. Does delaying both behind parts for half 1 cure the race?

The message names PE READ of wdown (block i=0, o=4, element offset 512) against SP WRITE of wupg, ring4 to 80, where PE had waited for ring4 up to 48. src/common/arena.py lines 77 and 78 give both tensors base d. The change moved own for blocks 4 to 7 from gate into attend, src/schedule.py lines 166 and 180. In attend, SP passes behind(k, 3) at line 160 and streams wupg with empty credits, and Pool pads wupg at line 165 with no wait of its own. Before, close of gate put those PE reads ahead of both writers. The parts matmul at line 180 follows the last own on PE and increments k.pe, so its count y.pe can order both writers after every wdown read of own.

~~~diff
--- a/src/dsdec/load.py
+++ b/src/dsdec/load.py
@@ -1,8 +1,8 @@
 from src.common import stream
 def cache(k, b):
     return k.a.lat[b][:], k.ins["dsdec_lat_past"][b].rearrange("(p j) c -> p j c", p=128), ()
-def columns_of(k, tile, name):
-    return tile[:, :, 0:352], k.ins["dsdec_w_" + name].rearrange("(b p) c -> p b c", p=128), ()
+def columns_of(k, tile, name, *credits):
+    return tile[:, :, 0:352], k.ins["dsdec_w_" + name].rearrange("(b p) c -> p b c", p=128), credits
 def values(k, b):
     return k.a.wuv[b][:], k.ins["dsdec_w_uv"].rearrange("(b p) h e -> p b (h e)", p=128)[:, b], ()
 def keys(k):
@@ -17,7 +17,9 @@
     return [*(cache(k, b) for b in range(4, 6)), rotary(k), *(values(k, b) for b in range(4))]
 def fourth(k):
     o = k.a.wo3[:], k.ins["dsdec_w_o"].rearrange("(b p) c -> p b c", p=128), ()
-    return [o, *stream.pieces(columns_of(k, k.a.wgate, "gate")), *stream.pieces(columns_of(k, k.a.wupg, "up")), *down(k)]
+    return [o, *stream.pieces(columns_of(k, k.a.wgate, "gate"))]
+def fifth(k, pe):
+    return [*stream.pieces(columns_of(k, k.a.wupg, "up", (k.pe, pe))), *down(k)]
 def down(k):
     w = k.ins["dsdec_w_down"].rearrange("(r i) c -> i r c", r=8)
     t = k.a.wdown3[:].rearrange("p (r o) c -> p r o c", o=3)
--- a/src/schedule.py
+++ b/src/schedule.py
@@ -162,7 +162,7 @@
         t = latent.turn(k, n)
         n = p = scores.pack(k, t)
         n = final.blank(k, n)
-        n = vectors.pad(k, vectors.pad(k, n, k.a.wgate), k.a.wupg)
+        n = vectors.pad(k, n, k.a.wgate)
         n = y = down.parts(k, down.own(k, n, range(4, 6)), 0)
         n = down.gated(k, n, range(2), y.pe)
         n = g = latent.gains(k, n, t.pe)
@@ -178,6 +178,9 @@
         n = e = weights.powers(k, n, 0, b.dve)
         n = v = scores.past(k, n, 1, range(5))
         n = y = down.parts(k, down.own(k, n, range(6, 8)), 1)
+        stream.run(k, plan3.WUP, load3.fifth(k, y.pe))
+        k.nc.gpsimd.wait_ge(k.pe, y.pe)
+        n = vectors.pad(k, n, k.a.wupg)
         n = f = weights.factors(k, n, 0, e.act)
         n = c = weights.turn(k, n, 0, f.dve)
         n = weights.maximum(k, n, 1, v.pe)
~~~

The wupg load and the wupg pad start after the PE count of parts for half 1, so the race on wdown should be gone. The kernel likely passes; a second fault in bank reuse of attend, unread in scores, weights and context, stays possible.

~~~text
tile_stack_loftr_citri_dsdec.py: 49 modules, 1742 lines
Relative error of output 0 in the simulator: 2.839e-03
Relative error of output 1 in the simulator: 3.354e-03
Relative error of output 2 in the simulator: 4.728e-03
1 passed
~~~

The fix was run again with one part left out at a time (lines of the changed kernel):
- src/dsdec/load.py:4: needed; without it: E   TypeError: dsdec_load__columns_of() takes 3 positional arguments but 4 were given
- src/dsdec/load.py:20: needed; without it: 
- src/schedule.py:165: needed; without it: E   concourse.bass_interp.WorkerRaceCondition: Worker process crashed during simulation: 1 (exit code 1), 5 (exit code 1), 6 (exit code 1), 7 (exit code 1), 8 (exit code 1)
- src/schedule.py:181: needed; without it: E   concourse._compat.FailWithoutRetryException: tile_critical(done=...) section critical_4610_attend (traced at src/schedule.py:158): no instruction of the body reads or writes timed_kernel/wupg_212:

## Why

In src/common/arena.py, lines 77 and 78 put wdown and wupg at one base d. The change moved down.own for blocks 4 to 7 from gate into attend, where the wupg load had empty credits and vectors.pad no wait of its own. The racing load waited for fin_gate >= 4, raised by gate's close, which covers no read in attend; RaceCondition names that load against PE's wdown read. With load and pad behind the k.pe count of parts after the last own, the check passed. Putting the early pad back raised WorkerRaceCondition, no tensor printed; leaving out load.py line 20 printed no error, so the runs do not isolate the load. In these runs wupg writes unordered with own's wdown reads failed, and writes ordered after them, by gate's close or that k.pe count, held.

Read before the verdict: src/schedule.py:100-179, src/schedule.py:180-258, src/common/arena.py:1-80, src/common/stream.py:1-50, src/common/arena.py:80-135, src/dsdec/load.py:1-34, src/dsdec/vectors.py:20-50, src/citri/down.py:1-69.
